# Will this change to a Trainium2 kernel pass its check?

The kernel runs 4 model parts in a row (lintf, samvit, mingru, tinystar) on the 8 cores of one Trainium2 chip. It is written with Tile and Bass and kept as a source tree under src/, which a build step joins into one file. The check builds it, runs it in the instruction-level simulator with the race detector on, and compares the outputs with a reference. The source before the change passes.

## The change

~~~diff
--- a/src/schedule.py
+++ b/src/schedule.py
@@ -67,20 +67,23 @@
     tables.use(k, "ln_exp")
     with section(k, "cols_samvit") as s:
         vectors.columns(k, s, "samvit", 3)
-def lintf_first_half(k, part):
-    if part == 0:
-        with section(k, "lin_mixed0") as s:
-            mix.mixed(k, s, 0)
-    if part == 1:
-        with section(k, "lin_norm0") as s:
-            lin_second.normed(k, s, 0, *lin_second.output(k, s, 0, None))
-    if part == 2:
-        with section(k, "lin_up0") as s:
-            lin_second.up(k, s, Ring(*lin_plan.REST[0]["ring"][0:2]))
-    if part == 3:
-        with section(k, "lin_down0") as s:
-            rows.to_rows(k, s, k.t["lin_y0"], k.t["lin_rows0"][:], lin_plan.REST[0]["rows"], [lin_second.down(k, s, Ring(lin_plan.REST[0]["ring"][2]), 0)])
-            s.holds(k.t["lin_rows0"])
+def first_half_mixed(k):
+    with section(k, "lin_mixed0") as s:
+        mix.mixed(k, s, 0)
+def first_half_output(k):
+    with section(k, "lin_output0") as s:
+        lin_second.output(k, s, 0, None)
+def first_half_norm(k):
+    with section(k, "lin_norm0") as s:
+        lin_second.normed(k, s, 0, None, None)
+def first_half_mlp(k):
+    with section(k, "lin_mlp0") as s:
+        ring = Ring(*lin_plan.REST[0]["ring"])
+        marks = lin_second.up(k, s, ring)
+        tables.use(k, "ln_exp")
+        m = lin_second.down(k, s, ring, 0, None, marks)
+        rows.to_rows(k, s, k.t["lin_y0"], k.t["lin_rows0"][:], lin_plan.REST[0]["rows"], [m])
+        s.holds(k.t["lin_rows0"])
 def samvit(k, take):
     with section(k, "sam_norm") as s:
         project_in.normed(k, s)
@@ -94,18 +97,20 @@
         s.holds(k.t["lin_rows1"], k.t["lin_y1"])
     outputs.send(k, "y0", 1)
     vectors.load(k, "tinystar", k.pool)
-    lintf_first_half(k, 0)
+    first_half_mixed(k)
     with section(k, "sam_attention") as s:
         sam_second.attend(k, s, sam_attention.run(k, s))
     exchange.pair_swap(k, "hidden_in", [(k.t["sam_hh"][:, 1], k.t["sam_hh"][:, 0])])
     take(6)
-    lintf_first_half(k, 1)
+    first_half_output(k)
     tables.use(k, "gelu")
     with section(k, "sam_mlp") as s:
         sam_second.mlp(k, s)
     exchange.pair_swap(k, "sums", [(k.t["sam_recv"][:], k.t["sam_send"][:])])
-    lintf_first_half(k, 2)
+    with section(k, "tin_pair_keys") as s:
+        tin_keys.pair_keys(k, s)
     tables.use(k, "ln_exp")
+    first_half_norm(k)
     with section(k, "min_cols") as s:
         vectors.columns(k, s, "mingru", 0)
     with section(k, "min_gain") as s:
@@ -117,27 +122,25 @@
     exchange.all_gather(k, "normed", k.t["min_h"][:], k.t["min_sh"][:].rearrange(FLAT), "R p c -> S p R c")
     exchange.all_gather(k, "x", k.t["min_x"][:], k.t["sam_y"][:, 0:4, :].rearrange(FLAT), "R p c -> S p R c")
     take(1, arrived="min_h")
-    with section(k, "tin_pair_keys") as s:
-        tin_keys.pair_keys(k, s)
     with section(k, "sam_rows") as s:
         rows.to_rows(k, s, k.t["sam_y"], k.t["sam_rows"][:], sam_plan.ROWS)
         s.holds(k.t["sam_y"], k.t["sam_rows"], k.t["ident"])
     with section(k, "tin_cols") as s:
         vectors.columns(k, s, "tinystar", 1)
-    lintf_first_half(k, 3)
+    with section(k, "tin_turn") as s:
+        tin_keys.turn(k, s, range(6))
     with section(k, "min_gates") as s:
         gates.run(k, s)
-    tables.use(k, "ln_exp")
+    tables.use(k, "gelu")
     exchange.all_to_all(k, "z", k.t["min_z"][:], k.t["min_zs"][:].rearrange(FLAT), "R p (S c) -> S p R c")
     take(4, sent="min_zs")
     with section(k, "min_own") as s:
         own.run(k, s)
+    first_half_mlp(k)
     outputs.send(k, "y1")
     outputs.send(k, "y0", 0)
     with section(k, "tin_pair_values") as s:
         tin_keys.pair_values(k, s)
-    with section(k, "tin_turn") as s:
-        tin_keys.turn(k, s, range(6))
     take(2)
     outputs.store(k, "y1")
     outputs.store(k, "y0")
--- a/src/tinystar/plan.py
+++ b/src/tinystar/plan.py
@@ -35,7 +35,7 @@
     ("odd", "tin_y", [P, 6, 12], BF),
     ("recv", "tin_rows", [96, 768], BF),
 ]
-TURN = (5, 6)
+TURN = (1, 2)
 NORM_A = (0, 1)
 Q, SWAP, KN, VN = 2, 3, 4, 0
 S, MAX = (5, 6, 7), 1
~~~

## Review

The change moves the first-half linear steps, the pair keys, the turn and table loads in src/schedule.py. What order, sections and helpers does the unchanged src/schedule.py set around these steps?

~~~text
$ cat -n src/schedule.py | sed -n '1,80p'
1	from contextlib import ExitStack
2	from src import outputs, setup
3	from src.common import arena, consts, exchange, rows, tables, vectors
4	from src.common.kit import Kit
5	from src.common.ring import Ring
6	from src.common.section import section
7	from src.common.stream import Stream
8	from src.lintf import loads as lin_loads
9	from src.lintf import mix, norm_in, query, state
10	from src.lintf import plan as lin_plan
11	from src.lintf import second as lin_second
12	from src.mingru import gates, own, stats
13	from src.mingru import loads as min_loads
14	from src.mingru import plan as min_plan
15	from src.mingru import second as min_second
16	from src.samvit import attention as sam_attention
17	from src.samvit import bias as sam_bias
18	from src.samvit import loads as sam_loads
19	from src.samvit import plan as sam_plan
20	from src.samvit import project_in
21	from src.samvit import second as sam_second
22	from src.tinystar import attention as tin_attention
23	from src.tinystar import keys as tin_keys
24	from src.tinystar import loads as tin_loads
25	from src.tinystar import plan as tin_plan
26	from src.tinystar import queries
27	from src.tinystar import second as tin_second
28	SLOTS = 16
29	FLAT = "p a b -> p (a b)"
30	ORDER = [*range(16), 0, 6, 7, 8, 9, 10, 11, 12, 13, 1, 2]
31	PLANS = (consts.PLAN, vectors.PLAN, lin_plan.TENSORS, sam_plan.TENSORS, min_plan.TENSORS, tin_plan.TENSORS)
32	def run(tc, ins, outs):
33	    with ExitStack() as es:
34	        k = Kit(tc, ins, outs)
35	        es.enter_context(arena.placed(k, PLANS, SLOTS))
36	        k.gathers = outputs.gathers(k)
37	        es.enter_context(exchange.opened(k, k.gathers))
38	        es.enter_context(tc.manual_schedule())
39	        groups = [*lin_loads.loads(ins), *sam_loads.loads(ins), *min_loads.loads(ins), *tin_loads.loads(ins)]
40	        groups[16:16] = [tin_loads.past(ins, "k"), tin_loads.past(ins, "v")]
41	        take = Stream(k, groups, ORDER).take
42	        pid = setup.first(k, take)
43	        take(3)
44	        sam_bias.load(k, k.sp, pid)
45	        setup.zeros(k)
46	        lintf(k, take)
47	        samvit(k, take)
48	        mingru(k, take)
49	        tinystar(k, take)
50	def lintf(k, take):
51	    with section(k, "lin_in") as s:
52	        state.run(k, s, norm_in.run(k, s, norm_in.stats(k, s)))
53	    exchange.all_gather(k, "state", k.t["lin_parts"][:], k.t["lin_part"][:].rearrange(FLAT), "R p c -> S p R c")
54	    take(6, sent="lin_part")
55	    vectors.load(k, "samvit", k.pool)
56	    vectors.load(k, "mingru", k.pool)
57	    with section(k, "lin_q") as s:
58	        query.run(k, s)
59	    with section(k, "cols_lintf") as s:
60	        vectors.columns(k, s, "lintf", 2)
61	    with section(k, "lin_attend1") as s:
62	        x2 = lin_second.output(k, s, 1, mix.mixed(k, s, 1, mix.state(k, s)))
63	        ready = lin_second.normed(k, s, 1, *x2)
64	        tables.use(k, "gelu")
65	        ring = Ring(*lin_plan.REST[1]["ring"])
66	        lin_second.down(k, s, ring, 1, x2[0], lin_second.up(k, s, ring, ready))
67	    tables.use(k, "ln_exp")
68	    with section(k, "cols_samvit") as s:
69	        vectors.columns(k, s, "samvit", 3)
70	def lintf_first_half(k, part):
71	    if part == 0:
72	        with section(k, "lin_mixed0") as s:
73	            mix.mixed(k, s, 0)
74	    if part == 1:
75	        with section(k, "lin_norm0") as s:
76	            lin_second.normed(k, s, 0, *lin_second.output(k, s, 0, None))
77	    if part == 2:
78	        with section(k, "lin_up0") as s:
79	            lin_second.up(k, s, Ring(*lin_plan.REST[0]["ring"][0:2]))
80	    if part == 3:
~~~

Lines 30 to 80 showed a slot ORDER list, the setup, and the lintf steps under a manual schedule. What does the rest of src/schedule.py order after line 80, around the moved steps?

~~~text
$ cat -n src/schedule.py | sed -n '80,159p'
80	    if part == 3:
81	        with section(k, "lin_down0") as s:
82	            rows.to_rows(k, s, k.t["lin_y0"], k.t["lin_rows0"][:], lin_plan.REST[0]["rows"], [lin_second.down(k, s, Ring(lin_plan.REST[0]["ring"][2]), 0)])
83	            s.holds(k.t["lin_rows0"])
84	def samvit(k, take):
85	    with section(k, "sam_norm") as s:
86	        project_in.normed(k, s)
87	    with section(k, "sam_kv") as s:
88	        project_in.keys_values(k, s)
89	    exchange.pair_swap(k, "kv", [(k.t["sam_k"][:, 1], k.t["sam_k"][:, 0]), (k.t["sam_v"][64:128, :], k.t["sam_v"][0:64, :])])
90	    take(4)
91	    with section(k, "sam_q") as s:
92	        project_in.queries(k, s)
93	        rows.to_rows(k, s, k.t["lin_y1"], k.t["lin_rows1"][:], lin_plan.REST[1]["rows"])
94	        s.holds(k.t["lin_rows1"], k.t["lin_y1"])
95	    outputs.send(k, "y0", 1)
96	    vectors.load(k, "tinystar", k.pool)
97	    lintf_first_half(k, 0)
98	    with section(k, "sam_attention") as s:
99	        sam_second.attend(k, s, sam_attention.run(k, s))
100	    exchange.pair_swap(k, "hidden_in", [(k.t["sam_hh"][:, 1], k.t["sam_hh"][:, 0])])
101	    take(6)
102	    lintf_first_half(k, 1)
103	    tables.use(k, "gelu")
104	    with section(k, "sam_mlp") as s:
105	        sam_second.mlp(k, s)
106	    exchange.pair_swap(k, "sums", [(k.t["sam_recv"][:], k.t["sam_send"][:])])
107	    lintf_first_half(k, 2)
108	    tables.use(k, "ln_exp")
109	    with section(k, "min_cols") as s:
110	        vectors.columns(k, s, "mingru", 0)
111	    with section(k, "min_gain") as s:
112	        stats.fold_gain(k, s)
113	def mingru(k, take):
114	    with section(k, "sam_finish") as s:
115	        stats.normed(k, s, sam_second.finish(k, s, 4))
116	    tables.use(k, "silu")
117	    exchange.all_gather(k, "normed", k.t["min_h"][:], k.t["min_sh"][:].rearrange(FLAT), "R p c -> S p R c")
118	    exchange.all_gather(k, "x", k.t["min_x"][:], k.t["sam_y"][:, 0:4, :].rearrange(FLAT), "R p c -> S p R c")
119	    take(1, arrived="min_h")
120	    with section(k, "tin_pair_keys") as s:
121	        tin_keys.pair_keys(k, s)
122	    with section(k, "sam_rows") as s:
123	        rows.to_rows(k, s, k.t["sam_y"], k.t["sam_rows"][:], sam_plan.ROWS)
124	        s.holds(k.t["sam_y"], k.t["sam_rows"], k.t["ident"])
125	    with section(k, "tin_cols") as s:
126	        vectors.columns(k, s, "tinystar", 1)
127	    lintf_first_half(k, 3)
128	    with section(k, "min_gates") as s:
129	        gates.run(k, s)
130	    tables.use(k, "ln_exp")
131	    exchange.all_to_all(k, "z", k.t["min_z"][:], k.t["min_zs"][:].rearrange(FLAT), "R p (S c) -> S p R c")
132	    take(4, sent="min_zs")
133	    with section(k, "min_own") as s:
134	        own.run(k, s)
135	    outputs.send(k, "y1")
136	    outputs.send(k, "y0", 0)
137	    with section(k, "tin_pair_values") as s:
138	        tin_keys.pair_values(k, s)
139	    with section(k, "tin_turn") as s:
140	        tin_keys.turn(k, s, range(6))
141	    take(2)
142	    outputs.store(k, "y1")
143	    outputs.store(k, "y0")
144	    with section(k, "min_attend") as s:
145	        min_second.attend(k, s)
146	    with section(k, "min_mlp") as s:
147	        min_second.mlp(k, s)
148	    tables.use(k, "ln_exp")
149	def tinystar(k, take):
150	    with section(k, "tin_attention") as s:
151	        ready = queries.normed(k, s)
152	        q = queries.spread_heads(k, s, ready)
153	        mk, mv = queries.new_key_value(k, s)
154	        p = tin_attention.probabilities(k, s, tin_attention.maxima(k, s, q, mk))
155	        tin_second.attend(k, s, tin_attention.values(k, s, p, mv))
156	    tables.use(k, "gelu")
157	    exchange.all_gather(k, "step", k.t["tin_hh"][:], k.t["tin_hn"][:].rearrange(FLAT), "R p c -> S p R c")
158	    with section(k, "min_rows") as s:
159	        rows.to_rows(k, s, k.t["min_y"], k.t["min_rows"][:], min_plan.ROWS)
~~~

Lines 70 to 80 showed three of the four old parts of lintf_first_half. What do output, normed, up and down in src/lintf/second.py read, write and wait on, and do they accept None?

~~~text
$ cat -n src/lintf/second.py | sed -n '1,80p'
1	from src.common import gelu, mm, norm, project
2	from src.common.kit import OP, P
3	from src.lintf import plan
4	from src.lintf.config import EPS, HT, KT, N, WIDTH
5	def output(k, s, half, mixed):
6	    b = plan.REST[half]
7	    x, mix, x2, x2b = k.t["lin_x"], k.t["lin_mix"], k.t["lin_x2"], k.t["lin_x2b"]
8	    residual = lambda m: (x[:, m * P : (m + 1) * P], k.t["ident"][:, half * N : half * N + N])
9	    w = mm.column_blocks([k.w["lin_wo"]], KT)
10	    out, m = project.project(k, s, b["out"], w, lambda kt: mix[:, kt, :], KT, KT, N, "lintf_b_o", residual, ready=lambda kt: [mixed])
11	    mm.idle(k, s, half, b["norm"][0])
12	    xb, xf = project.split_sum(k, s, "lin", out, b["out"], [m])
13	    s.holds(x, mix, x2, x2b, k.t["ident"], k.t["vec_lintf"], k.slot_of["lin_wo"])
14	    return xf, xb
15	def normed(k, s, half, xf, xb):
16	    b, x2, x2b = plan.REST[half], k.t["lin_x2"], k.t["lin_x2b"]
17	    idle = (3 * half, 4 * half, b["ring"][0])
18	    ready = norm.feature_norm(k, s, "lin", x2[:], x2b[:], k.t["lin_hn"], range(KT), WIDTH, EPS, "lintf_g_m", "lintf_b_m", b["norm"], (xf, xb), idle)
19	    s.holds(x2, x2b, *(k.t["lin_" + n] for n in ("sq", "c", "t", "rstd", "hn")), k.t["ones"], k.t[EPS], k.t["cols_lintf"])
20	    return ready
21	def up(k, s, ring, ready=(None,) * KT):
22	    h, hid = k.t["lin_hn"], k.t["lin_hid"]
23	    w = mm.column_blocks([k.w["lin_up0"], k.w["lin_up1"]], 8)
24	    marks = gelu.up(k, s, ring, lambda kt: h[:, kt, :], ready, w, KT, HT, N, "lintf_b_mup", hid)
25	    s.holds(h, hid, k.t["ident"], k.t["vec_lintf"], k.slot_of["lin_up0"], k.slot_of["lin_up1"])
26	    return marks
27	def down(k, s, ring, half, xf=None, ready=(None,) * HT):
28	    hid, y = k.t["lin_hid"], k.t[f"lin_y{half}"]
29	    w = mm.row_blocks([k.w["lin_down0"], k.w["lin_down1"]], 8)
30	    for _, b, out, m in gelu.down(k, s, ring, hid, ready, w, HT, KT, N, "lintf_b_mdown"):
31	        m = ring.free(b, s.dve.tensor_tensor(y[:], out, k.t["lin_x2"][:], OP.add, after=[m, xf], last=[k.banks[b]]))
32	    s.holds(hid, y, k.t["lin_x2"], k.t["ident"], k.t["vec_lintf"], k.slot_of["lin_down0"], k.slot_of["lin_down1"])
33	    return m
~~~

Lines 8 to 11 of src/schedule.py showed that the lintf plan module is imported as lin_plan. What are its tensor offsets, the REST ring slots and the bank assignments in src/lintf/plan.py?

~~~text
$ cat -n src/lintf/plan.py | sed -n '1,80p'
1	from src.common.kit import BF, F32, P
2	TENSORS = [
3	    ("even", "lin_x", [P, 512], BF),
4	    ("even", "lin_st", [P, 6], F32),
5	    ("even", "lin_mv", [P, 2], F32),
6	    ("even", "lin_rs", [P, 1], F32),
7	    ("even", "lin_xn", [P, 512], BF),
8	    ("even", "lin_h", [P, 4, P], BF),
9	    ("even", "lin_min", [P, 512], F32),
10	    ("even", "lin_k", [P, 512], BF),
11	    ("even", "lin_v", [P, 4, 129], BF),
12	    ("even", "lin_part", [P, 4, 65], BF),
13	    ("recv", "lin_parts", [P, 8, 260], BF),
14	    ("even", "lin_q", [P, 4, P], BF),
15	    ("even", "lin_sbd", [P, 4, P], BF),
16	    ("even", "lin_ksum", [P, 4, 1], F32),
17	    ("even", "lin_qk", [P, 4, 64], BF),
18	    ("even", "lin_r", [P, 4, 64], F32, "lin_xn"),
19	    ("even", "lin_mix", [P, 4, 64], BF),
20	    ("even", "lin_x2", [P, 4, 64], F32),
21	    ("even", "lin_x2b", [P, 4, 64], BF, "lin_xn"),
22	    ("even", "lin_sq", [P, 4, 64], BF),
23	    ("even", "lin_c", [P, 4, 64], F32, "lin_k"),
24	    ("even", "lin_t", [P, 4, 64], F32, "lin_v"),
25	    ("even", "lin_rstd", [P, 64], F32, "lin_part"),
26	    ("even", "lin_hn", [P, 4, 64], BF),
27	    ("even", "lin_hid", [P, 16, 64], BF, "lin_min"),
28	    ("even", "lin_y0", [P, 4, 64], BF),
29	    ("even", "lin_y1", [P, 4, 64], BF),
30	    ("even", "lin_rows1", [64, 512], BF, "lin_h"),
31	]
32	TP, COLS, K, V, STATE, Q, TOTAL = (0, 1, 4, 5), 7, 2, 3, (4, 5), 6, 7
33	REST = {
34	    1: dict(den=0, num=1, out=2, norm=(3, 4), ring=(5, 6, 7), rows=0),
35	    0: dict(den=0, num=1, out=2, norm=(3, 0), ring=(1, 2, 3), rows=0),
36	}
~~~

src/schedule.py lines 102 to 143 and the lintf plan gave the order; hazards: slots of lin_up0 to lin_down1 across take(1) and take(4), banks 1 to 3 (ring) and TURN, lin_hn and lin_x2 living longer, output(0) marks dropped. How does Stream.take map ORDER to slots and reuse them?

~~~text
$ cat -n src/common/stream.py | sed -n '1,70p'
1	from math import prod
2	from src.common.arena import SLOT
3	from src.common.kit import P
4	RUN = 512
5	SEMS = 4
6	PATTERNS = {1: ("p (a) -> p a",), 2: ("p (a b) -> p a b",), 3: ("p (a b c) -> p a b c",)}
7	def whole(src, *shape):
8	    return [(lambda v: v, src)], shape
9	def strips(src, *shape):
10	    n = shape[-1]
11	    return [(lambda v, c=c: v[:, :, c : min(c + RUN, n)], src[:, :, c : min(c + RUN, n)]) for c in range(0, n, RUN)], shape
12	def cols(w, lo=0, hi=None):
13	    hi = w.shape[1] if hi is None else hi
14	    return strips(w[:, lo:hi].rearrange("(k p) n -> p k n", p=P), w.shape[0] // P, hi - lo)
15	def rows(w, lo, hi):
16	    return strips(w[lo * P : hi * P, :].rearrange("(k p) n -> p k n", p=P), hi - lo, w.shape[1])
17	def side_by_side(*ws):
18	    kk, n = ws[0].shape
19	    pieces = [(lambda v, i=i: v[:, :, i, :], w[:, :].rearrange("(k p) n -> p k n", p=P)) for i, w in enumerate(ws)]
20	    return pieces, (kk // P, len(ws), n)
21	class Stream:
22	    def __init__(self, k, groups, order):
23	        self.k, self.groups, self.order, self.next = k, list(groups), order, 0
24	        self.sems = [k.tc.alloc_semaphore(f"load{i}") for i in range(SEMS)]
25	        self.gates = k.tc.alloc_semaphore("gate")
26	    def load(self, queue):
27	        k, i, group, sem = self.k, self.order[self.next], self.groups[self.next], self.sems[self.next % SEMS]
28	        slot, at, n, done = k.slots[i], 0, 0, {}
29	        with k.tc.tile_critical(name=f"load{self.next}", done=done):
30	            for name, (pieces, shape) in group:
31	                size = prod(shape)
32	                view = slot[:, at : at + size].rearrange(*PATTERNS[len(shape)], **dict(zip("abc", shape)))
33	                for select, src in pieces:
34	                    queue.dma_start(out=select(view), in_=src).then_inc(sem, 16)
35	                    n += 16
36	                k.w[name], k.slot_of[name] = view, slot
37	                at += size
38	            assert at <= SLOT, group
39	            done[(sem, n)] = [slot[:]]
40	        self.next += 1
41	    def gate(self, name, sent):
42	        k, t = self.k, self.k.t[name][:]
43	        with k.tc.tile_critical(name=f"gate_{name}", done={(self.gates, 1): [t]}):
44	            (k.sp.clobber_nop if sent else k.sp.keepalive_nop)([k.sp.lower_ap(t)])
45	            k.sp.nop().then_inc(self.gates, 1)
46	    def take(self, n, sent=None, arrived=None, queue=None):
47	        if sent or arrived:
48	            self.gate(sent or arrived, bool(sent))
49	        for _ in range(n):
50	            self.load(queue or self.k.sp)
~~~

Stream.load fills slot ORDER[next] with groups[next] and rebinds the weight name to that slot, so a late reader could meet a refilled slot. The moved tin_pair_keys and tin_turn sections come from src/tinystar/keys.py. Which tensors, banks and engines do pair_keys, turn and pair_values use?

~~~text
$ cat -n src/tinystar/keys.py | sed -n '1,70p'
1	from src.common import mm
2	from src.common.arena import bank
3	from src.common.kit import BF, OP, P
4	from src.common.ring import Ring
5	from src.tinystar import plan
6	from src.tinystar.config import FAR, MAIN, PAIRS
7	def masks(k, s):
8	    m = k.t["tin_masks"]
9	    view = m[:].rearrange("p i (c a h) -> p i c a h", c=PAIRS, a=2)
10	    z = s.pool.memset(m[:], 0.0)
11	    s.pool.memset(view[0:64, 0, :, 1, :], FAR, after=[z])
12	    s.pool.memset(view[64:128, 0, :, 0, :], FAR)
13	    by_seq = m[:, 1].rearrange("p (b h) -> p b h", h=12)
14	    s.pool.affine_select(by_seq, by_seq, [[-1, 12], [0, 12]], OP.is_equal, FAR, base=0, channel_multiplier=1)
15	    for name in ("q", "kn", "vn"):
16	        s.pool.memset(k.t["tin_" + name][:], 0.0)
17	    s.holds(m, *(k.t["tin_" + n] for n in ("q", "kn", "vn")))
18	def pair_up(k, s, name, slot):
19	    main = k.w[name].rearrange("p (c a) (j e) -> p c a j e", a=2, e=64)
20	    dst = slot[:, 0:3840].rearrange("p (c j a e) -> p c j a e", c=PAIRS, j=MAIN, a=2)
21	    for a in range(2):
22	        s.pool.tensor_copy(dst[:, :, :, a, :], main[:, :, a])
23	    k.w[name + "2"], k.w[name + "2_tail"] = dst, slot[:, 3840:4608].rearrange("p (c e) -> p c e", c=PAIRS)
24	    s.holds(slot, k.slot_of[name])
25	    return k.w[name + "2_tail"]
26	def pair_keys(k, s):
27	    tail = pair_up(k, s, "tin_k", k.slot_of["lin_wo"])
28	    for a in (0, 64):
29	        s.pool.tensor_copy(tail[:, :, a : a + 64], k.w["tin_k_tail"])
30	def turn(k, s, pairs):
31	    main, tail, kt, tt = k.w["tin_k2"], k.w["tin_k2_tail"], k.t["tin_kt"], k.t["tin_tt"]
32	    ring = Ring(*plan.TURN)
33	    for c in pairs:
34	        b, credit = ring.take()
35	        ps = bank(k, b, [P, 6, P], BF)
36	        tiles = [(ps[:, j, :], main[:, c, j].rearrange("p a e -> p (a e)")) for j in range(MAIN)] + [(ps[:, MAIN, :], tail[:, c, :])]
37	        m = mm.transposes(s.pe, tiles, k.t["ident"][:], after=credit)
38	        copy = (s.dve.tensor_copy, s.act.copy)[c % 2]
39	        copy(kt[:, c], ps[:, 0:MAIN], after=[m])
40	        ring.free(b, copy(tt[:, c], ps[:, MAIN]))
41	    s.holds(kt, tt, k.t["ident"], k.slot_of["lin_wo"], *(k.banks[b] for b in plan.TURN))
42	def pair_values(k, s):
43	    tail = pair_up(k, s, "tin_v", k.slot_of["tin_k"])
44	    s.pool.memset(tail, 0.0)
45	    for a in (0, 64):
46	        s.pool.tensor_copy(tail[a : a + 64, :, a : a + 64], k.w["tin_v_tail"][a : a + 64])
~~~

Memory lifetimes depend on the arena opened at schedule line 35 with groups such as even and recv. How does src/common/arena.py place tensors, and which overlays does it make?

~~~text
$ cat -n src/common/arena.py | sed -n '1,80p'
1	from contextlib import contextmanager
2	from src.common.kit import BF, F32, P
3	PRIVATE = ("const", "recv", "keys")
4	SHARED = ("even", "odd")
5	SLOT = 4608
6	def size_of(shape, dtype):
7	    n = 4 if dtype == F32 else 2
8	    for s in shape[1:]:
9	        n *= s
10	    return (n + 31) // 32 * 32
11	def layout(plans, slots):
12	    end = {r: 0 for r in PRIVATE + SHARED}
13	    spots = {}
14	    for plan in plans:
15	        at = {r: end[r] if r in PRIVATE else 0 for r in end}
16	        for region, name, shape, dtype, *over in plan:
17	            assert name not in spots, name
18	            if over:
19	                spots[name] = spots[over[0]]
20	                continue
21	            spots[name] = (region, at[region])
22	            at[region] += size_of(shape, dtype)
23	        for r in end:
24	            end[r] = max(end[r], at[r])
25	    base, total = {}, slots * SLOT * 2
26	    for r in PRIVATE + SHARED:
27	        base[r], total = total, total + end[r]
28	    return {name: base[region] + at for name, (region, at) in spots.items()}, total
29	@contextmanager
30	def placed(k, plans, slots):
31	    nc = k.nc
32	    spots, total = layout(plans, slots)
33	    with nc.sbuf_tensor("arena", [P, total // 2], BF) as arena:
34	        base = nc.lookup_mloc(arena).addr
35	        for plan in plans:
36	            for _, name, shape, dtype, *_ in plan:
37	                k.t[name] = nc.alloc_sbuf_tensor_at(name, list(shape), dtype, offset=base + spots[name])
38	        k.slots = [nc.alloc_sbuf_tensor_at(f"slot{i}", [P, SLOT], BF, offset=base + i * SLOT * 2) for i in range(slots)]
39	        k.banks = [nc.alloc_psum_tensor(f"bank{i}", [P, 512], F32) for i in range(8)]
40	        yield
41	def bank(k, i, shape, dtype=F32, base=0):
42	    n = 1
43	    for s in shape[1:]:
44	        n *= s
45	    ap = k.banks[i][:, :]
46	    if dtype == BF:
47	        ap = ap.bitcast(BF)
48	    ap = ap[base : base + shape[0], 0:n]
49	    if len(shape) == 3:
50	        ap = ap.rearrange("p (a b) -> p a b", a=shape[1])
51	    return ap
~~~

Order between moved steps rests on section and its holds calls. What does src/common/section.py wait on or release when a section opens and closes?

~~~text
$ cat -n src/common/section.py | sed -n '1,80p'
1	from contextlib import contextmanager
2	NAMES = ("pe", "act", "dve", "pool")
3	class Lane:
4	    def __init__(self, name, engine, sem, done):
5	        self.engine, self.sem, self.done, self.n, self.passed = engine, sem, done, 0, {}
6	        self.serial = name == "pool"
7	    def wait(self, *marks):
8	        for lane, n in filter(None, marks):
9	            if self.passed.get(id(lane), 0) < n:
10	                self.engine.wait_ge(lane.sem, n)
11	                self.passed[id(lane)] = n
12	    def count(self, inst, last=()):
13	        inst.then_inc(self.sem, 1)
14	        self.n += 1
15	        if last:
16	            self.done.setdefault((self.sem, self.n), []).extend(t[:] for t in last)
17	        return self, self.n
18	    def __getattr__(self, name):
19	        call = getattr(self.engine, name)
20	        def counted(*args, after=(), last=(), **kw):
21	            self.wait(*after, (self, self.n) if self.serial else None)
22	            return self.count(call(*args, **kw), last)
23	        return counted
24	class Section:
25	    def __init__(self, k):
26	        self.done, self.held = {}, []
27	        self.lanes = [Lane(n, getattr(k, n), k.sems[n], self.done) for n in NAMES]
28	        self.pe, self.act, self.dve, self.pool = self.lanes
29	    def holds(self, *tensors):
30	        self.held += [t[:] for t in tensors]
31	    def close(self):
32	        for lane in self.lanes:
33	            if lane.n:
34	                self.done.setdefault((lane.sem, lane.n), []).extend(self.held)
35	@contextmanager
36	def section(k, name):
37	    s = Section(k)
38	    with k.tc.tile_critical(name=name, done=s.done):
39	        yield s
40	        s.close()
~~~

section.close marks held tensors at each lane's last count, other releases go through last=, and None marks are dropped by the filter in Lane.wait. Arena line 15 restarts even and odd at 0 for each plan, and lin_hn and lin_x2 now stay live past min_own. Which mingru tensors lie in even in src/mingru/plan.py?

~~~text
$ cat -n src/mingru/plan.py | sed -n '1,60p'
1	from src.common.kit import BF, F32, P
2	TENSORS = [
3	    ("recv", "min_h", [P, 8, 256], BF),
4	    ("recv", "min_x", [P, 8, 256], BF),
5	    ("odd", "min_sh", [P, 4, 64], BF),
6	    ("odd", "min_srs", [P, 64], F32),
7	    ("recv", "min_z", [P, 8, 40], BF),
8	    ("odd", "min_ssq", [P, 4, 64], BF),
9	    ("even", "min_own", [P, 4, 40], BF),
10	    ("const", "min_halfb", [P, 1], F32),
11	    ("even", "min_th", [P, 320], F32),
12	    ("even", "min_feed", [P, 320], F32),
13	    ("even", "min_side", [P, 320], F32),
14	    ("even", "min_keep", [P, 320], F32),
15	    ("even", "min_shut", [P, 320], F32),
16	    ("even", "min_trail", [P, 320], F32),
17	    ("even", "min_zs", [P, 8, 40], BF),
18	    ("even", "min_x2", [P, 4, 40], F32),
19	    ("even", "min_x2b", [P, 4, 40], BF),
20	    ("even", "min_sq", [P, 4, 40], BF),
21	    ("even", "min_t", [P, 4, 40], F32),
22	    ("even", "min_rstd", [P, 40], F32),
23	    ("even", "min_hm", [P, 4, 40], BF),
24	    ("even", "min_act", [P, 12, 40], F32, "min_th"),
25	    ("even", "min_hid", [P, 12, 40], BF, "min_keep"),
26	    ("even", "min_y", [P, 4, 40], BF),
27	    ("even", "min_rows", [40, 512], BF),
28	]
29	STATS = 3
30	F, U, Y = 4, 5, 6
31	OUT, NORM = 7, (None, 0)
32	GATE, UP, DOWN, ROWS = 1, 2, 3, 4
~~~

By the printed sizes lin_x2 lies at even 10944 to 11968, over min_hm from 10720, min_y from 11040 and min_rows from 11360; lin_hid at 3168 lies over min_side and min_keep. min_own lies at even 0 to 320. Which even tensors and banks does gates.run in src/mingru/gates.py write while lin_hn and lin_x2 are live?

~~~text
$ cat -n src/mingru/gates.py | sed -n '1,60p'
1	from src.common import mm, vectors
2	from src.common.arena import bank
3	from src.common.kit import ACT, OP, P
4	from src.mingru import plan
5	from src.mingru.config import FIRST, FROM, KT, LAST, T
6	def project(k, s):
7	    h, w = k.t["min_h"], k.w["min_w3"]
8	    for b, i in ((plan.F, 2), (plan.U, 1), (plan.Y, 0)):
9	        out = bank(k, b, [P, T])
10	        yield out, mm.chain(s.pe, [(out, w[:, kt, i, :], h[:, 0:FROM, kt * 64 : kt * 64 + 64]) for kt in range(KT)])
11	    s.holds(h, k.slot_of["min_w3"])
12	def run(k, s):
13	    th, feed, side, keep, shut, trail, zs = (k.t["min_" + n] for n in ("th", "feed", "side", "keep", "shut", "trail", "zs"))
14	    (f, mf), (u, mu), (y, my) = project(k, s)
15	    m = s.act.activation(th[:], f, ACT.Tanh, bias=k.t["min_halfb"][:], scale=0.5, after=[mf], last=[k.banks[plan.F]])
16	    ms = s.dve.tensor_scalar(shut[:], th[:], -0.5, 0.5, OP.mult, OP.add, after=[m])
17	    mk = s.dve.tensor_scalar(keep[:], th[:], 0.5, 0.5, OP.mult, OP.add)
18	    my = s.act.activation(side[:], y, ACT.Silu, after=[my], last=[k.banks[plan.Y]])
19	    mu = s.dve.scalar_tensor_tensor(feed[:], u, vectors.column(k, "mingru_b_u"), shut[:], OP.add, OP.mult, after=[mu, ms], last=[k.banks[plan.U]])
20	    m = s.dve.tensor_tensor_scan(trail[:], keep[:], feed[:], 0.0, OP.mult, OP.add, after=[mk, mu])
21	    s.dve.wait(m, my)
22	    for lo, n, a in ((0, FIRST, 0), (8 * FIRST, LAST, FIRST)):
23	        cut = lambda t: t[:, lo : lo + 8 * n].rearrange("p (s c) -> p s c", s=8)
24	        m = s.dve.tensor_tensor(zs[:, :, a : a + n], cut(trail), cut(side), OP.mult)
25	    s.holds(th, feed, side, keep, shut, trail, zs, k.t["min_halfb"], k.t["cols_mingru"])
26	    return m
~~~

gates writes even 320 to 8640. Where do the docs say how the done map of tile_critical and its semaphores order one section after another?

~~~text
$ grep -rnE tile_critical docs
(library or docs, not printed)
~~~

The grep pointed to docs/trainium-docs/programming-models/02-tile.md, lines 118 to 140 for critical sections. What does an engine wait for with done=, and how are semaphores of successive sections counted?

~~~text
$ cat -n docs/trainium-docs/programming-models/02-tile.md | sed -n '114,180p'
(library or docs, not printed)
~~~

02-tile.md lines 151 to 157 say that with done= Tile orders what stands in the body behind the work that came earlier on the same tensors, takes two tensors that alloc_sbuf_tensor_at put on shared bytes under different names as aliases (not a self-built SBTensorHandle), and raises the body's own wait_ge on a listed semaphore by its count at entry. setup.py, rows.py and the semaphore setup remain unread. Does the changed kernel pass the check?

## Verdict

1. The change splits lin_output0 from lin_norm0, moves norm behind sam_mlp, pair_keys ahead of norm, tin_turn before min_gates on banks 1 and 2, and up plus down behind min_own.
2. Lost marks: norm gets None, but second.py lines 13 and 19 hold x2 and x2b; 02-tile.md lines 153 and 157 give the cross-section waits.
3. Memory: lin_x2 lies at even 10944 to 11968, lin_hn at 12480 to 12992. Gates writes 320 to 8640, and min_own lies at 0 to 320. min_hm, min_y and min_rows overlap lin_x2, but belong to later sections. lin_hid overlaps min_side and min_keep, whose readers in gates come first and are held; 02-tile.md line 154 has such aliases ordered at the edges of sections.
4. Slots: ORDER has 27 entries. Slots 1 and 2 return at indices 25 and 26. The printed takes sum to 26 without setup, so setup takes one at most and the mlp precedes their reload. tin_k, index 16, is taken before pair_keys.
5. Banks: turn holds both of its banks, 1 and 2.
6. Weightiest risk, lin_x2 and lin_hn overwritten, does not fire. Unread rows and setup stay open, likely harmless.

Forecast: passes.

## The check

~~~text
tile_stack_lintf_samvit_mingru_tinystar.py: 50 modules, 1472 lines
Relative error of output 0 in the simulator: 2.576e-03
Relative error of output 1 in the simulator: 3.557e-03
Relative error of output 2 in the simulator: 4.698e-03
Relative error of output 3 in the simulator: 5.228e-03
1 passed
~~~

## What the pass rests on

The changed kernel passed, as forecast. The merged section lin_mlp0 lost the section edge between up and down, and down now depends on the marks that up returns. What does the check report when down gets its default None marks?

The marks carry the ACT counts of the two gelu writes of lin_hid to the PE matmuls of down. Before the change, lin_up0 and lin_down0 were separate sections, so Tile ordered them through the held lin_hid. Between the instructions of one tile_critical body Tile adds no waits (02-tile.md line 118), and down's bank 3 has no credit in the ring. Without marks, nothing orders the PE reads of lin_hid behind the ACT writes, so the race detector should raise RaceCondition on lin_hid, likely even where the timing happens to leave right values.

~~~diff
--- a/src/schedule.py
+++ b/src/schedule.py
@@ -81,7 +81,7 @@
         ring = Ring(*lin_plan.REST[0]["ring"])
         marks = lin_second.up(k, s, ring)
         tables.use(k, "ln_exp")
-        m = lin_second.down(k, s, ring, 0, None, marks)
+        m = lin_second.down(k, s, ring, 0)
         rows.to_rows(k, s, k.t["lin_y0"], k.t["lin_rows0"][:], lin_plan.REST[0]["rows"], [m])
         s.holds(k.t["lin_rows0"])
 def samvit(k, take):
~~~

The build should accept the kernel; the run should stop with a data race, RaceCondition, between the ACT gelu write of lin_hid and a PE matmul read of it in lin_mlp0.

~~~text
tile_stack_lintf_samvit_mingru_tinystar.py: 50 modules, 1472 lines
E   concourse.bass_interp.WorkerRaceCondition: Worker process crashed during simulation: 1 (exit code 1), 2 (exit code 1), 3 (exit code 1), 4 (exit code 1), 5 (exit code 1), 6 (exit code 1), 7 (exit code 1), 8 (exit code 1)
E   Worker 1 raised bass_rust.RaceCondition: Single-core race (core 0)
E   READ(timed_kernel/lin_hid_134) without proper synchronization with prior op WRITE(timed_kernel/lin_hid_134) which is Activation instruction #77, but this READ is only synchronized with Activation instructions through #76.
E   Prior Instruction I-2440 : ACT Activation wait:S[DMAHOSTGEN3_88]>=32 out=[dt.bfloat16@timed_kernel/lin_hid_134_set:[[1024, 128], [1, 512]]] in=[dt.float32@bank1_set:[[512, 128], [1, 512]], 0, 1, 0] func=ActivationFunctionType.Gelu_apprx_tanh  update:S[lane_act]++1 layer=timed_kernel
E   Current Instruction I-2484 :  PE Matmult wait:S[DMASW0_88]>=16 out=[dt.float32@bank3_set:[[512, 128], [1, 64]]] in=[dt.bfloat16@timed_kernel/lin_hid_134_set:[[1024, 128], [1, 64]], dt.bfloat16@timed_kernel/slot4_231_set:[[4608, 128], [1, 128]]] start_tensor_calc=True stop_tensor_calc=False tile_size=(128, 128) tile_position=(0, 0)  layer=timed_kernel
E   Prior WRITE AP: PhysicalAccessPattern(ap=[[1024, 128], [1, 512]], offset=0, dtype=dt.bfloat16, dynamic_ap_info=None, memref='timed_kernel/lin_hid_134', memsetref='timed_kernel/lin_hid_134_set', shape_register=None, bass_ap=None)
E   Current READ AP: PhysicalAccessPattern(ap=[[1024, 128], [1, 64]], offset=0, dtype=dt.bfloat16, dynamic_ap_info=None, memref='timed_kernel/lin_hid_134', memsetref='timed_kernel/lin_hid_134_set', shape_register=None, bass_ap=None)
E   Shadow view of prior WRITE:388
E   Shadow view of current READ:415
E   Prior Instruction Traceback:
E     File "test_sim_stack_lintf_samvit_mingru_tinystar.py", line 1161, in test_tile_stack_lintf_samvit_mingru_tinystar
E       _rtest()
E     File "test_sim_stack_lintf_samvit_mingru_tinystar.py", line 867, in test_tile_stack_lintf_samvit_mingru_tinystar
E       _ret = tile_stack_lintf_samvit_mingru_tinystar_kernel(tc, ins, outs)
E     File "src/main.py:6, in tile_stack_lintf_samvit_mingru_tinystar_kernel
E       schedule__run(tc, ins, outs)
E     File "src/schedule.py:48, in schedule__run
E       schedule__mingru(k, take)
E     File "src/schedule.py:139, in schedule__mingru
E       schedule__first_half_mlp(k)
E     File "src/schedule.py:82, in schedule__first_half_mlp
E       marks = lintf_second__up(k, s, ring)
E     File "src/lintf/second.py:24, in lintf_second__up
E       marks = common_gelu__up(k, s, ring, lambda kt: h[:, kt, :], ready, w, lintf_config__KT, lintf_config__HT, lintf_config__N, "lintf_b_mup", hid)
E     File "src/common/gelu.py:12, in common_gelu__up
E       m = s.act.activation(hid[:, lo : lo + len(ms), :], hp, common_kit__ACT.Gelu_apprx_tanh, after=[m], last=[k.banks[b]])
E     File "src/common/section.py:22, in counted
E       return self.count(call(*args, **kw), last)
E   Current Instruction Traceback:
E     File "test_sim_stack_lintf_samvit_mingru_tinystar.py", line 1161, in test_tile_stack_lintf_samvit_mingru_tinystar
E       _rtest()
E     File "test_sim_stack_lintf_samvit_mingru_tinystar.py", line 867, in test_tile_stack_lintf_samvit_mingru_tinystar
E       _ret = tile_stack_lintf_samvit_mingru_tinystar_kernel(tc, ins, outs)
E     File "src/main.py:6, in tile_stack_lintf_samvit_mingru_tinystar_kernel
E       schedule__run(tc, ins, outs)
E     File "src/schedule.py:48, in schedule__run
E       schedule__mingru(k, take)
E     File "src/schedule.py:139, in schedule__mingru
E       schedule__first_half_mlp(k)
E     File "src/schedule.py:84, in schedule__first_half_mlp
...
E     File "src/common/mm.py:7, in common_mm__chain
E       inst = pe.engine.matmul(out, lhsT, rhs, start=i == 0, stop=i == len(mms) - 1)
E   caused by RuntimeError: in instruction I-2484: OpDebugInfo(OpDebugInfoData { op_name: None, tensorizer_id: None, filename: Some("tile_stack_lintf_samvit_mingru_tinystar.py"), lineno: Some(297), bass_funcname: Some("common_mm__chain"), kernel_name: Some("test_tile_stack_lintf_samvit_mingru_tinystar:timed_kernel"), 
E   (The other workers' errors are in this exception's `raised`, and on stderr.)
1 failed
~~~

## Why

In src/schedule.py, first_half_mlp puts up and down into one section, lin_mlp0. Tile inserts no waits between the instructions of a tile_critical body (02-tile.md, line 118); here the marks that up returns, counts on lane_act for the gelu writes of lin_hid, reach gelu.down as ready through src/lintf/second.py line 30. The changed kernel passed. With these marks alone taken away, worker 1 raised RaceCondition: the PE read of lin_hid was synchronized with Activation instructions only through #76, while the write was #77. The runs do not isolate the rest, such as the bytes of lin_x2 or the TURN banks.

For the first half, down's reads of lin_hid passed behind a separate up section that holds lin_hid, and in a shared section with up's marks; in the shared section without marks they raced.

Read before the verdict: src/schedule.py:1-80, src/schedule.py:80-159, src/lintf/second.py:1-80, src/lintf/plan.py:1-80, src/common/stream.py:1-70, src/tinystar/keys.py:1-70, src/common/arena.py:1-80, src/common/section.py:1-80, src/mingru/plan.py:1-60, src/mingru/gates.py:1-60, docs/trainium-docs/programming-models/02-tile.md:114-180.
